# Will this change to a Trainium2 kernel pass its check?

The kernel runs 3 model parts in a row (pythia, gemma, granited) on the 8 cores of one Trainium2 chip. It is written with Tile and Bass and kept as a source tree under src/, which a build step joins into one file. The check builds it, runs it in the instruction-level simulator with the race detector on, and compares the outputs with a reference. The source before the change passes.

## The change

~~~diff
--- a/src/common/plan.py
+++ b/src/common/plan.py
@@ -64,8 +64,9 @@
     "granited: kv_raw kv s0 small s1 s2 s3 s4 s5 s6 const recv act xm gain recv2 xt",
     "gemma: down1 hid3 wo zr out mine tok first xs x1,"
     "granited: kv_raw kv s0 small s1 s2 s3 s4 s5 s6 s7 const recv act xm gain recv2 xt",
-    "gemma: out tok first xs x1, granited: kv_raw kv s0 small s1 s2 s3 s4 s5 s6 s7 s8 s9 rows s10 s11 s12 s13 s14 const"
+    "gemma: out mine tok first xs x1, granited: kv_raw kv s0 small s1 s2 s3 s4 s5 s6 s7 s8 s9 s10 s12 s13 s14 const"
     " recv act xm gain recv2 xt, shared: shared",
+    "granited: kv_raw kv s0 small s1 s2 s3 s4 s5 s6 s7 s8 s9 rows s10 s11 s12 s13 s14 const recv act xm gain recv2 xt",
 )
 BANKS = {
     "pythia": {
@@ -76,10 +77,11 @@
     "gemma": {
         "xT": (0, 1, 6), "k": (2,), "v": (3,), "rot": (7,), "q": (4, 5),
         "scores": (2, 7, 6, 6), "probs": (3, 1, 1, 1), "mix": (3, 7, 7, 7),
-        "gain": (0, 2), "warm": (4, 5, 5, 5), "row": (1,), "y": (2, 3), "mean_y": (0,), "mean_x": (6,), "x1T": (0, 7),
-        "r2": (6,), "unit": (4, 5, 2, 3), "unit_relay": (2, 3, 4, 5, 0, 1), "down": (6, 7), "mean_z": (0,),
+        "gain": (0, 2), "warm": (4, 5, 5, 5), "row": (*9 * (1,), 4, 4, 4), "y": (2, 3), "mean_y": (0,), "mean_x": (6,), "x1T": (0, 7),
+        "r2": (6,), "unit": (4, 5, 2, 3), "unit_relay": (2, 3, 4, 5, 0, 1), "mean_z": (4,),
+        "down": (6, 7, 6, 7, 5, 0, 5, 0),
     },
-    "granited": {"s": (6,), "kt": (5, 0), "mm": (1, 2, 3), "small": (4,)},
+    "granited": {"s": (6,), "kt": (5, 0, 5, 0, 6, 7, 6, 7, 5, 0, 5, 0), "mm": (1, 2, 3), "small": (4,)},
 }
 def check():
     for line in LIVE:
--- a/src/gemma/down.py
+++ b/src/gemma/down.py
@@ -1,48 +1,43 @@
 from src.common.base import ALU, F32, P
 from src.common.exchange import open_block, row_halves
 from src.common.handover import store
-from src.common.matmul import accumulate
+from src.common.matmul import accumulating
 from src.common.vector import add_scaled, times
 from src.gemma.config import COLS, D, NG, NT
 from src.gemma.consts import row_gain
 from src.gemma.oproj import my_share, scale, share
 from src.gemma.plan import allocate_down
+NEXT = 32
+STEP = 6
 ORDER = [(r, g, j) for some in (range(3), (3,)) for g in range(NG) for r in some for j in range(3)]
 def partial(k, t, half):
-    z = k.bank("down", [P, COLS])
-    accumulate(k.nc, z[:], [(k.hid[t, g][:, r, j, :], k.w_down[9 * r + 3 * g + j][half]) for r, g, j in ORDER])
-    return z
+    return [(k.hid[t, g][:, r, j, :], k.w_down[9 * r + 3 * g + j][half]) for r, g, j in ORDER]
 def product(k, t):
     nc, send, z = k.nc, k.z_send[t % 2], k.zg[t % 2]
-    nc.scalar.copy(send[:], partial(k, t, 0)[:])
+    steps = range(STEP - 1, len(ORDER), STEP)
+    ps = k.bank("down", [P, COLS])
+    yield from accumulating(nc, ps[:], partial(k, t, 0), steps)
+    nc.scalar.copy(send[:], ps[:])
     k.ex_out.to_mate(lambda rank: k.z_recv[t][:], lambda rank: send[:], k.z_recv[t])
-    nc.vector.tensor_tensor(out=z[:], in0=partial(k, t, 1)[:], in1=k.z_recv[t][:], op=ALU.add)
+    ps = k.bank("down", [P, COLS])
+    yield from accumulating(nc, ps[:], partial(k, t, 1), steps)
+    nc.vector.tensor_tensor(out=z[:], in0=ps[:], in1=k.z_recv[t][:], op=ALU.add)
     my_share(k, t, "z", z[:])
-    k.last_part = times(nc, z[:], z[:], k.g_m2[:])
+    times(nc, z[:], z[:], k.g_m2[:])
 def finish(k, t):
     add_scaled(k.nc, k.out_mine[t][:], k.zg[t % 2][:], scale(k, t, "z"), k.x1[:, t, :])
-    rows = k.out_rows[t]
-    if t:
-        k.ex_out.root(rows, k.out_mine[t][:], lambda rank: rows[:, rank, :])
-    else:
-        k.ex_out.all_gather(row_halves(lambda rank, part: rows[part, rank, :], k.out_mine[t]), rows, 32)
+    rows, mine, n = k.out_rows[t], k.out_mine[t], 0 if t else NEXT
+    if n:
+        k.ex_out.all_gather(row_halves(lambda rank, part: rows[part, rank, :], mine[0:n]), rows[0:n], n // 2)
+    k.ex_out.root(rows[n:P], mine[n:P], lambda rank: rows[n:P, rank, :])
 def store_tile(k, t):
     store(k, k.nc.sync, slice(P * t, P * t + P), slice(0, D), k.out_rows[t][:].rearrange("p r c -> p (r c)"))
 def next_rows(k):
-    return k.out_rows[0][0:32].rearrange("p r c -> p (r c)")[:, 0:2048]
-def down(k):
+    return k.out_rows[0][0:NEXT].rearrange("p r c -> p (r c)")[:, 0:2048]
+def begin(k):
     k.map.free("xs")
     k.g_m2 = row_gain(k, k.map.tile("xs", "g_m2", [P, COLS], F32), 1)
     allocate_down(k)
-    k.ex_out = open_block(k, "gemma_out", [k.rows["z"], *k.z_recv, *k.out_rows], 3 * NT, 6)
-    for t in range(NT):
-        product(k, t)
-        share(k, t, "z")
-        if t:
-            finish(k, t - 1)
-        else:
-            k.ex_hid.settle()
-        yield
-def finish_last(k):
-    finish(k, NT - 1)
+    k.ex_out = open_block(k, "gemma_out", [k.rows["z"], *k.z_recv, *k.out_rows], 3 * NT + 1, 6)
+    return [product(k, t) for t in range(NT)]
 
--- a/src/granited/attention.py
+++ b/src/granited/attention.py
@@ -37,11 +37,10 @@
                 out = ps[32 * j : 32 * j + 32, c, 0:129]
                 blockwise(k.nc, out, qx[rows, lo : lo + 32], kt[rows, b, 0:129], i == 0, i == 7)
     return ps
-def projections(k, l, xt, gain, wkv, beside_norm):
+def projections(k, l, xt, gain, wkv):
     v, s, c = k.nc.vector, k.nc.scalar, k.const
     g = gram(k, xt)
     xg, parts = scaled_input(k, xt, gain, g, BATCH)
-    wkv = beside_norm() or wkv
     (wq,) = of(k, l, "wq")
     ps, ms = qkv_matmuls(k, xg, wq, wkv, lambda: mean_square(k, parts, c["ones"][:]))
     r = rstd(k, ms)
@@ -88,11 +87,12 @@
                     first, last = (cc, h, i) == (0, 0, 0), (cc, h, i) == (1, 1, 3)
                     blockwise(k.nc, mix[32 * j : 32 * j + 32, :], probs, values, first, last)
     return mix
-def attention(k, l, xt, gain, wkv, beside_norm=lambda: None):
+def attention(k, l, xt, gain, wkv):
     v, s, t = k.nc.vector, k.nc.scalar, k.nc.tensor
-    qkv, r = projections(k, l, xt, gain, wkv, beside_norm)
+    qkv, r = projections(k, l, xt, gain, wkv)
     s_ps = scores(k)
     vx = new_values(k, qkv, r)
+    behind(k, l, "scores")
     bias, sums, pn, tot, rinv, pr = (small(k, name, 1) for name in ("bias", "sums", "pn", "tot", "rinv", "pr"))
     row_shift(k.nc, bias[:], s_ps[:, :, 0:129])
     p = act(k, "p", [128, 2, 128])
@@ -116,6 +116,5 @@
     k.loads.advance(gate)
     mg = k.recv["mg", l % 2]
     k.ex.all_gather(lambda rank: [(mg[64 * g0 : 64 * g0 + 64, rank, :], send[:, g0, :]) for g0 in range(2)], mg, 32)
-    behind(k, l, "mix")
     return mg
 
--- a/src/granited/layers.py
+++ b/src/granited/layers.py
@@ -9,37 +9,34 @@
 from src.granited.keys import BLOCKS, join_kv, key_blocks
 from src.granited.mlp import down, mlp
 from src.granited.residual import add_and_gather, finish, open_output, project_out, transpose_own
-def constants(k):
+def prepare(k):
     build_early(k)
     build_patterns(k)
     zero_backgrounds(k)
-def prepare(k):
-    constants(k)
     k.gains = transpose_rows(k, k.gain_rows[:], "const", "gains")
+    build_rotations(k)
+    build_late(k)
     yield
     key_blocks(k, 0, BLOCKS[:2])
-    yield
     key_blocks(k, 0, BLOCKS[2:])
+    k.loads.advance()
+    k.wkv = join_kv(k, 0)
 def take_input(k, x):
-    own_columns(k, k.own[:], x, OWN)
-    k.xt = transpose_rows(k, x, "xt", "xt_in")
     k.gain_a = gain_tile(k, "g_a", 0)
-def first_attention(k):
     k.ex = open_block(k, "granited", list(k.recv.values()), 4 * LAYERS - 1, 2)
     k.nc.scalar.preload_act_table(ACTF.Sqrt)
-    def beside_norm():
-        wkv = join_kv(k, 0)
-        build_rotations(k)
-        return wkv
-    mg = attention(k, 0, k.xt, k.gain_a, None, beside_norm)
+    k.xt = transpose_rows(k, x, "xt", "xt_in")
+    own_columns(k, k.own[:], x, OWN)
+def first_layer(k):
+    mg = attention(k, 0, k.xt, k.gain_a, k.wkv)
     k.xr = transpose_own(k)
-    build_late(k)
-    return mg
+    behind_attention(k, 0, mg)
 def layer(k, l):
     gain = gain_tile(k, "g_a", l)
     wkv = join_kv(k, l)
     behind_attention(k, l, attention(k, l, k.xt, gain, wkv))
 def behind_attention(k, l, mg):
+    behind(k, l, "mix")
     gain = gain_tile(k, "g_m", l)
     ps = project_out(k, l, mg)
     k.xr = add_and_gather(k, ps, k.xr, k.recv["xm", l % 2])
@@ -47,12 +44,14 @@
     if l == LAYERS - 1:
         open_output(k)
     hg = mlp(k, l, k.recv["xm", l % 2], gain)
+    behind(k, l, "hid")
     if l + 1 < LAYERS:
         key_blocks(k, l + 1, BLOCKS[:2])
     ps = down(k, l, hg)
     if l + 1 < LAYERS:
         k.xt = k.recv["xa", l % 2]
         k.xr = add_and_gather(k, ps, k.xr, k.xt)
+        behind(k, l, "out")
         key_blocks(k, l + 1, BLOCKS[2:])
     else:
         finish(k, ps, k.xr)
--- a/src/granited/loads.py
+++ b/src/granited/loads.py
@@ -2,7 +2,7 @@
 from src.common.stream import Batches, Load, whole
 from src.granited.config import E, HID, KCH, LAYERS, OWN
 from src.granited.plan import place
-PLAN = (2, 3, 3, 0, 1, 0, 1, 1, 2, 3, 3, 3, 3, 3, 3, 2)
+PLAN = (2, 3, 3, 1, 1, 1, 2, 5, 2, 3, 3, 3, 2, 2)
 def tile(k, name, layer, shape):
     region = place(name, layer)
     k.map.free(region)
--- a/src/granited/plan.py
+++ b/src/granited/plan.py
@@ -6,7 +6,7 @@
 SLOTS = (
     (0, 1, 2, 3, 4, 5, 6, 0, 1, 2),
     (3, 7, 4, 5, 6, 0, 1, 2, 8, 9),
-    (10, 11, 12, 13, 14, 3, 7, 4, 5, 6),
+    (10, 12, 13, 14, 11, 3, 7, 4, 5, 6),
 )
 def place(name, layer):
     return f"s{SLOTS[layer][UNITS.index(name)]}"
--- a/src/schedule.py
+++ b/src/schedule.py
@@ -2,15 +2,16 @@
 from src.common.relay import Relay
 from src.gemma import loads as gemma_loads
 from src.gemma import plan as gemma_plan
-from src.gemma.down import down, finish_last, next_rows, store_tile
+from src.gemma.down import begin as down_begin, finish, next_rows, store_tile
 from src.gemma.gate_up import later_groups
 from src.gemma.heads import first_pair, first_tile, fold_gains, k_and_v, open_kv, second_pair
 from src.gemma.middle import first_group, late_attention
+from src.gemma.oproj import share
 from src.granited import loads as granited_loads
 from src.granited import plan as granited_plan
 from src.granited.config import LAYERS
 from src.granited.consts import load_small
-from src.granited.layers import behind_attention, first_attention, layer, prepare, take_input
+from src.granited.layers import first_layer, layer, prepare, take_input
 from src.pythia import loads as pythia_loads
 from src.pythia import plan as pythia_plan
 from src.pythia.down import down as pythia_down
@@ -57,25 +58,29 @@
     load_small(k)
     k.loads.advance()
     later_groups(g, k.loads.advance)
-    tiles, steps = down(g), prepare(k)
-    run(tiles, 1)
-    k.loads.advance(g.last_part)
+    k.loads.advance()
+    (p0, p1, p2, p3), steps = down_begin(g), prepare(k)
+    run(p0)
+    g.ex_hid.settle()
     run(steps, 1)
-    run(tiles, 1)
-    run(steps, 1)
-    k.loads.advance(g.last_part)
-    store_tile(g, 0)
-    run(tiles, 1)
+    run(p1, 2)
+    share(g, 0, "z")
+    run(p1, 4)
     run(steps)
-    k.loads.advance(g.last_part)
-    store_tile(g, 1)
-    run(tiles)
-    k.loads.advance(g.last_part)
+    finish(g, 0)
+    run(p1)
     take_input(k, next_rows(g))
-    k.behind_send[0, "mix"] = [lambda: finish_last(g)]
-    k.behind_send[0, "x"], k.behind_send[1, "mix"] = [lambda: store_tile(g, 2)], [lambda: store_tile(g, 3)]
-    behind_attention(k, 0, first_attention(k))
-    g.ex_out.settle()
+    k.behind_send = {
+        (0, "scores"): [lambda: share(g, 1, "z"), lambda: run(p2, 1)],
+        (0, "mix"): [lambda: run(p2, 4), lambda: finish(g, 1), lambda: run(p2, 1), lambda: store_tile(g, 0)],
+        (0, "x"): [lambda: run(p2)],
+        (0, "hid"): [lambda: run(p3, 1), lambda: share(g, 2, "z"), lambda: run(p3, 5), lambda: store_tile(g, 1)],
+        (0, "out"): [lambda: run(p3, 4), lambda: finish(g, 2), lambda: run(p3), k.loads.advance],
+        (1, "scores"): [lambda: share(g, 3, "z")],
+        (1, "mix"): [lambda: finish(g, 3), lambda: store_tile(g, 2)],
+        (1, "hid"): [lambda: store_tile(g, 3), g.ex_out.settle],
+    }
+    first_layer(k)
     return k
 def schedule(program, ins, outs):
     p = pythia_stages(program, ins["pythia"], outs[0])
~~~

## Review

The unit names map to regions by SLOTS. Which names stand in UNITS, and which other tiles does the granited plan allocate?

~~~text
$ cat -n src/granited/plan.py | sed -n '1,80p'
1	from src.common.arena import Map
2	from src.common.base import F32
3	from src.common.layer import Layer
4	from src.granited.config import BATCH, D, KCH, KT_PITCH, LAYERS, OWN
5	UNITS = ("kc", "wq", "vc", "wo", "wgu0", "wgu1", "wgu2", "wgu3", "wd0", "wd1")
6	SLOTS = (
7	    (0, 1, 2, 3, 4, 5, 6, 0, 1, 2),
8	    (3, 7, 4, 5, 6, 0, 1, 2, 8, 9),
9	    (10, 11, 12, 13, 14, 3, 7, 4, 5, 6),
10	)
11	def place(name, layer):
12	    return f"s{SLOTS[layer][UNITS.index(name)]}"
13	def begin(program, ins, out):
14	    k = Layer(program, Map(program.arena, "granited"), ins, out)
15	    m, c, k.streamed, k.behind_send = k.map, {}, {}, {}
16	    k.gain_rows = m.tile("gain_rows", "gain_rows", [2 * LAYERS, D])
17	    for name, shape in (
18	        ("kt", [BATCH, KT_PITCH]), ("angles", [2, 32]), ("mask", [BATCH]), ("ones", [128]),
19	        ("rot_q0", [128]), ("rot_q1", [128]), ("rot_k", [128]),
20	        ("qx", [BATCH * 32 + 32]), ("ptx", [4, 16 * 32 + 32]), ("keep", [2, 64]),
21	        ("swap", [2, 2, 32]), ("full", [128]), ("rep_m", [4, BATCH]),
22	    ):
23	        c[name] = m.tile("const", name, [128] + shape)
24	    c["wide"], c["one"] = m.tile("const", "wide", [1, 2, 4, 32]), m.tile("const", "one", [1, 1])
25	    c["cs"] = m.tile("const", "cos_sin", [128, 2], F32)
26	    k.own = m.tile("const", "x_own", [BATCH, OWN])
27	    k.const = c
28	    k.recv = {}
29	    for name, region, shape in (
30	        ("mg", "recv", [8, 2 * BATCH]), ("xm", "xm", [KCH, BATCH]), ("hg", "recv", [2, KCH * BATCH]),
31	        ("xa", "recv2", [KCH, BATCH]),
32	    ):
33	        for l in range(2):
34	            k.recv[name, l] = m.tile(region, f"{name}_{l}", [128] + shape)
35	    return k
~~~

The granited plan does not show what the free and tile calls of Map do. How does the arena place a tile in a region?

~~~text
$ cat -n src/common/arena.py | sed -n '1,80p'
1	from src.common.base import BF16, BYTES, F32
2	from src.common.plan import ALIGN, BANKS, REGIONS, check
3	BANK_BYTES = 2048
4	def tile_bytes(shape, dtype):
5	    size = BYTES[dtype]
6	    for n in shape[1:]:
7	        size *= n
8	    return (size + ALIGN - 1) // ALIGN * ALIGN
9	def by_slice(steps, tiles):
10	    return [(tile, i) for (a, b), tile in zip(steps, tiles) for i in range(b - a)]
11	class Arena:
12	    def __init__(self, sbuf, psum):
13	        check()
14	        self.sbuf, self.psum, self.made = sbuf, psum, 0
15	    def bank(self, n, shape, dtype=F32, name="ps"):
16	        self.made += 1
17	        return self.psum.tile(list(shape), dtype, name=f"{name}_{self.made}", offset=n * BANK_BYTES)
18	class Map:
19	    def __init__(self, arena, layer):
20	        self.arena, self.regions, self.banks = arena, REGIONS[layer], BANKS.get(layer, {})
21	        self.used, self.turns = dict.fromkeys(self.regions, 0), {}
22	        self.calls = dict.fromkeys(self.banks, 0)
23	    def _reserve(self, region, name, size):
24	        start, room = self.regions[region]
25	        at = self.used[region]
26	        assert at + size <= room, (region, name, at, size, room)
27	        self.used[region] = at + size
28	        return start + at
29	    def tile(self, region, name, shape, dtype=BF16):
30	        at = self._reserve(region, name, tile_bytes(shape, dtype))
31	        return self.arena.sbuf.tile(list(shape), dtype, name=name, offset=at)
32	    def tiles(self, region, name, n, shape, dtype=BF16):
33	        return [self.tile(region, f"{name}{i}", shape, dtype) for i in range(n)]
34	    def turn(self, region, name, shape, dtype=BF16, n=2):
35	        size = tile_bytes(shape, dtype)
36	        if (region, name) not in self.turns:
37	            self.turns[region, name] = [self._reserve(region, name, n * size), size, 0]
38	        at, room, count = ring = self.turns[region, name]
39	        assert size <= room, (region, name, size, room)
40	        ring[2] += 1
41	        return self.arena.sbuf.tile(list(shape), dtype, name=name, offset=at + count % n * room)
42	    def free(self, *regions):
43	        for region in regions:
44	            self.used[region] = 0
45	            for key in [k for k in self.turns if k[0] == region]:
46	                del self.turns[key]
47	    def bank(self, use, shape, dtype=F32):
48	        banks = self.banks[use]
49	        n = banks[self.calls[use] % len(banks)]
50	        self.calls[use] += 1
51	        return self.arena.bank(n, shape, dtype, use)
~~~

The one generator of the down stage in schedule.py is to be replaced by one generator per tile. What do share, my_share and scale do in the gemma oproj file, and which tiles and banks do they use?

~~~text
$ cat -n src/gemma/oproj.py | sed -n '1,80p'
1	from src.common.base import P
2	from src.common.matmul import accumulating, transposed
3	from src.common.norms import gain, rstd_pow, square_sum
4	from src.common.vector import add_scaled, times
5	from src.gemma.config import COLS, EPS, ROOT_D
6	MEANS = "yxz"
7	def my_share(k, t, n, values):
8	    i = MEANS.index(n)
9	    square_sum(k.nc, values, k.junk[:, 0 : values.shape[1]], ROOT_D, k.tok[t]["mine"][:, i : i + 1])
10	def share(k, t, n):
11	    nc, i = k.nc, MEANS.index(n)
12	    ps = k.bank("row", [1, P])
13	    nc.tensor.matmul(ps[:], k.tok[t]["mine"][:, i : i + 1], k.consts.ident32[:], start=True, stop=True)
14	    row = k.row[n][32 * t : 32 * t + 1, :]
15	    nc.scalar.copy(row, ps[:])
16	    block = k.ex_out if n == "z" else k.ex_mix
17	    block.everyone(k.rows[n][32 * t : 32 * t + 8, :], row, "R p q -> S (R p) q")
18	def output_projection(k, t):
19	    y = k.bank("y", [P, COLS])
20	    yield from accumulating(k.nc, y[:], [(k.mixT[t][:, i // 2, i % 2, :], k.wo[:, i, :]) for i in range(16)], (7,))
21	    my_share(k, t, "y", y[:])
22	    times(k.nc, k.yg[t][:], y[:], k.g_a2[:])
23	def scale(k, t, n):
24	    nc, eight = k.nc, slice(32 * t, 32 * t + 8)
25	    ps = k.bank("mean_" + n, [P, 1])
26	    nc.tensor.matmul(ps[:], k.rows[n][eight, :], k.consts.ones32[eight, 0:1], start=True, stop=True)
27	    r = k.tok[t]["r"][:, 2 * MEANS.index(n) : 2 * MEANS.index(n) + 2]
28	    nc.vector.tensor_scalar_add(r[:, 0:1], ps[:], EPS)
29	    rstd_pow(k, r[:, 1:2], r[:, 0:1])
30	    return r[:, 1:2]
31	def residual(k, t):
32	    r = scale(k, t, "y")
33	    add_scaled(k.nc, k.x1[:, t, :], k.yg[t][:], r, k.xs[:, t, :])
34	    my_share(k, t, "x", k.x1[:, t, :])
35	def mlp_input(k, t):
36	    nc = k.nc
37	    main = k.x1[:, t, 0:256].rearrange("p (m j) -> p j m", j=2)
38	    rest = k.x1[:, t, 256:288].rearrange("p (m j) -> p j m", j=2)
39	    ps = transposed(k, "x1T", [P, 2, P], [main[:, j, :] for j in range(2)])
40	    ps_rest = transposed(k, "x1T", [16, 2, P], [rest[:, j, :] for j in range(2)])
41	    a, b = k.x1T[t]
42	    for j in range(2):
43	        gain(nc, "dve", a[:, j, :], ps[:, j, :], k.gm[:, j : j + 1])
44	    k.ex_h.everyone(k.h_main[t][:].rearrange("p (R j) q -> p R j q", j=2), a[:], "R p j q -> S p R j q")
45	    for j in range(2):
46	        k.last_x1T = nc.vector.tensor_scalar_mul(b[:, j, :], ps_rest[:, j, :], k.gr[:, j : j + 1])
47	    k.ex_h.everyone(k.h_rest[t][:], b[:], "R i j q -> S (R i) j q")
48	def mlp_scale(k, t):
49	    r = scale(k, t, "x")
50	    yield
51	    gain(k.nc, "dve", k.diag[:], k.consts.ident32[:], r)
52	    yield
53	    ps = k.bank("r2", [P, P])
54	    k.nc.tensor.matmul(ps[:], k.consts.ones32[:], k.diag[:], start=True, stop=True)
55	    k.nc.vector.tensor_copy(k.r2[:, t, :], ps[:])
~~~

The exchange blocks are opened with numbers such as 3 * NT and 6. How does open_block bound and count the exchanges, and how does to_mate wait?

~~~text
$ cat -n src/common/exchange.py | sed -n '1,80p'
1	import concourse.bass as bass
2	from src.common.base import GROUP, N_CORES
3	from src.common.routes import BY_XOR, TO_ROOT, arms, engines, route
4	RING = 59
5	class Exchange:
6	    def __init__(self, tc):
7	        self.tc, self.blocks = tc, []
8	def open_block(k, name, outs, arrivals, lanes):
9	    blocks = k.exchange.blocks
10	    blocks.append(Block(k.exchange.tc, name, outs, arrivals, lanes, first=not blocks))
11	    return blocks[-1]
12	class Block:
13	    def __init__(self, tc, name, outs, arrivals, lanes, first):
14	        self.tc = tc
15	        n = RING if first else arrivals + lanes
16	        self.block = tc.collective(replica_groups=GROUP, shared_outs=[o[:] for o in outs], sems=n, stream=name)
17	        self.cc = self.block.__enter__()
18	        slots = list(self.cc.sems)[n - arrivals - lanes :]
19	        self.arrivals, self.lanes = slots[:arrivals], slots[arrivals:]
20	        self.unread = []
21	        self.expected = {}
22	    def arrival(self):
23	        sem = self.arrivals.pop(0)
24	        self.expected[id(sem)] = 0
25	        return sem
26	    def landed(self, sem, acquire):
27	        return self.cc.wait_inc(sem, self.expected.pop(id(sem)), acquire=[a[:] for a in acquire])
28	    def _lane(self):
29	        lane = self.lanes.pop(0)
30	        self.lanes.append(lane)
31	        while any(u[0] is lane for u in self.unread):
32	            self.settle_oldest()
33	        return lane
34	    def settle_oldest(self):
35	        lane = self.unread[0][0]
36	        mine = [u for u in self.unread if u[0] is lane]
37	        self.unread = [u for u in self.unread if u[0] is not lane]
38	        count = sum(u[1] for u in mine)
39	        sources = [source for u in mine for source in u[2]]
40	        self.cc.wait_inc(lane, count, acquire_for_writing=sources, block_collective=True)
41	    def settle(self, keep=0):
42	        while len(self.unread) > keep:
43	            self.settle_oldest()
44	    def release(self, tile):
45	        while any(source.tensor.name == tile[:].tensor.name for u in self.unread for source in u[2]):
46	            self.settle_oldest()
47	    def _sent(self, lane, count, sources):
48	        if self.block is not None:
49	            self.block.__exit__(None, None, None)
50	            self.block = None
51	        self.unread.append((lane, count, sources))
52	    def broadcast(self, dst, src, to=None, **pattern):
53	        arrived, lane = to or self.arrivals.pop(0), self._lane()
54	        inc = self.cc.remote_dma_broadcast_einops(dst, src, remote_sem=arrived, local_sem=lane, **pattern)
55	        self._sent(lane, self.tc.nc.gpsimd.remote_dma_broadcast_local_sem_inc, [src])
56	        if to is None:
57	            self.cc.wait_inc(arrived, inc, acquire=[dst])
58	        else:
59	            self.expected[id(to)] += inc
60	    def everyone(self, dst, src, pattern):
61	        self.broadcast(dst, src, repeat=pattern)
62	    def direct(self, sends, landing, packets=None):
63	        arrived, lane = self.arrivals.pop(0), self._lane()
64	        due, sent = [], set()
65	        for rank, chip in arms(self.tc):
66	            due = due or arriving(sends, chip)
67	            mine = [(route(chip[rank], chip[to], mask), chip[to], dst, src) for to, mask, dst, src in sends(rank, chip)]
68	            self.cc.remote_dma_fused([transfer(*one, arrived, packets) for one in mine], local_sem=lane)
69	            sent.add(sum(engines(mask) for mask, *_ in mine))
70	            if len(set(due)) > 1 and due[rank]:
71	                self.cc.wait_inc(arrived, due[rank], acquire=[landing[:]])
72	        (count,) = sent
73	        self._sent(lane, count, [src for *_, src in mine])
74	        if len(set(due)) == 1:
75	            self.cc.wait_inc(arrived, due[0], acquire=[landing[:]])
76	    def to_mate(self, dst, src, landing):
77	        self.direct(lambda rank, chip: [(rank ^ 1, None, dst(rank), src(rank))], landing)
78	    def pair(self, slots, src, landing):
79	        two = lambda rank: ((rank ^ 1, 0x00FF), (rank, 0xFF00))
80	        self.direct(lambda rank, chip: [(to, mask, slots[rank & 1], src) for to, mask in two(rank)], landing)
~~~

The gemma_out block needs 4 mate exchanges, 4 shares and 5 finish sends, 13 = 3 * 4 + 1, which matches the arrivals. How do root, all_gather and row_halves handle partial rows such as rows[32:P] and mine[0:32]?

~~~text
$ cat -n src/common/exchange.py | sed -n '80,150p'
80	        self.direct(lambda rank, chip: [(to, mask, slots[rank & 1], src) for to, mask in two(rank)], landing)
81	    def to_half(self, halves, landing, packets, turn):
82	        def sends(rank, chip):
83	            some = range(rank // 4, N_CORES, 2)
84	            pairs = [(to, BY_XOR[chip[to].pnc ^ chip[rank].pnc ^ turn & 1]) for to in some]
85	            return [(to, 1 << e, *half) for to, two in pairs for e, half in zip(two, halves(rank))]
86	        self.direct(sends, landing, packets)
87	    def root(self, dst, src, slot):
88	        n = src.shape[0] // 8
89	        def sends(rank, chip):
90	            mask = [e for e in range(16) if TO_ROOT[rank // 4] >> e & 1]
91	            return [(0, 1 << e, slot(rank)[n * i : n * i + n], src[n * i : n * i + n]) for i, e in enumerate(mask)]
92	        self.direct(sends, dst, n)
93	    def all_to_all(self, halves, landing, packets):
94	        def sends(rank, chip):
95	            pairs = [(to, BY_XOR[chip[to].pnc ^ chip[rank].pnc]) for to in range(N_CORES)]
96	            return [(to, 1 << e, *half) for to, two in pairs for e, half in zip(two, halves(rank, to))]
97	        self.direct(sends, landing, packets)
98	    def all_gather(self, halves, landing, packets):
99	        self.all_to_all(lambda rank, to: halves(rank), landing, packets)
100	def arriving(sends, chip):
101	    due = [0] * N_CORES
102	    for sender in range(N_CORES):
103	        for to, mask, *_ in sends(sender, chip):
104	            due[to] += engines(route(chip[sender], chip[to], mask))
105	    return due
106	def transfer(mask, to, dst, src, arrived, packets):
107	    there = bass.Dst(dst, rid=to.rid, pnc=to.pnc, write_sem=arrived.sem)
108	    if packets is None:
109	        return bass.RemoteDMATransfer(dma_engine_mask=mask, srcs=[src], dsts=[there])
110	    form = bass.DmaForm("packet", rows=packets)
111	    return bass.RemoteDMATransfer(dma_engine_mask=mask, pieces=[([bass.Src(src)], [there])], forms=[form])
112	def row_halves(place, src):
113	    n = src.shape[0] // 2
114	    return lambda rank: [(place(rank, rows), src[rows]) for rows in (slice(0, n), slice(n, 2 * n))]
~~~

The diff edits the behind hooks in granited attention. Where exactly do they stand, and what else shares the vector, scalar and tensor engines there?

~~~text
$ cat -n src/granited/attention.py | sed -n '1,80p'
1	from src.common.base import ACTF, ALU, BF16, F32
2	from src.common.matmul import accumulate, blockwise
3	from src.common.order import apart
4	from src.common.softmax import exp_rows, row_shift
5	from src.common.vector import add_scaled
6	from src.granited.config import BATCH, E, GRP, KCH
7	from src.granited.loads import of
8	from src.granited.norm import gram, mean_square, rstd, scaled_input, small
9	def behind(k, l, what):
10	    for step in k.behind_send.get((l, what), ()):
11	        step()
12	def act(k, name, shape, dtype=BF16):
13	    return k.map.turn("act", name, shape, dtype, n=1)
14	def qkv_matmuls(k, xg, wq, wkv, between):
15	    ps = k.bank("mm", [128, 3, BATCH])
16	    for c in range(KCH):
17	        for j in range(2):
18	            w = wq[:, c, 128 * j : 128 * j + 128]
19	            blockwise(k.nc, ps[:, j, :], w, xg[:, c, :], c == 0 and j == 0, c == KCH - 1)
20	    mid = between()
21	    accumulate(k.nc, ps[:, 2, :], [(wkv[:, c, :], xg[:, c, :]) for c in range(KCH)], first=False, skip_group_check=True)
22	    return ps, mid
23	def rotate(k, qkv):
24	    ps = k.bank("mm", [128, GRP, BATCH])
25	    ps_k = k.bank("small", [128, BATCH])
26	    for g in range(GRP):
27	        blockwise(k.nc, ps[:, g, :], k.const[f"rot_q{g % 2}"][:], qkv[:, g // 2, :], g == 0, True)
28	    k.last_rotated = accumulate(k.nc, ps_k[:], [(k.const["rot_k"][:], qkv[:, 2, :])])
29	    return ps, ps_k
30	def scores(k):
31	    qx, kt, ps = k.const["qx"], k.const["kt"], k.bank("s", [128, 2, 512])
32	    for i in range(8):
33	        for j in range(4):
34	            for c in range(2):
35	                b, rows = 8 * j + i, slice(64 * c, 64 * c + 64)
36	                lo = 32 * b - 4 * i
37	                out = ps[32 * j : 32 * j + 32, c, 0:129]
38	                blockwise(k.nc, out, qx[rows, lo : lo + 32], kt[rows, b, 0:129], i == 0, i == 7)
39	    return ps
40	def projections(k, l, xt, gain, wkv, beside_norm):
41	    v, s, c = k.nc.vector, k.nc.scalar, k.const
42	    g = gram(k, xt)
43	    xg, parts = scaled_input(k, xt, gain, g, BATCH)
44	    wkv = beside_norm() or wkv
45	    (wq,) = of(k, l, "wq")
46	    ps, ms = qkv_matmuls(k, xg, wq, wkv, lambda: mean_square(k, parts, c["ones"][:]))
47	    r = rstd(k, ms)
48	    qkv = act(k, "qkv", [128, 3, BATCH])
49	    s.copy(qkv[:], ps[:])
50	    s.preload_act_table(ACTF.Exp)
51	    rot, rot_k = rotate(k, qkv)
52	    if l == 0:
53	        k.loads.advance(k.last_rotated)
54	    v.tensor_mul(
55	        c["qx"][:, 0 : 32 * BATCH].rearrange("p (b f) -> p b f", f=32)[:, :, 0:GRP],
56	        rot[:].rearrange("p g b -> p b g"), r[:].unsqueeze(2).to_broadcast([128, BATCH, GRP]),
57	    )
58	    v.tensor_mul(c["kt"][:, :, 128:129], rot_k[:].unsqueeze(2), r[:].unsqueeze(2))
59	    return qkv, r
60	def new_values(k, qkv, r):
61	    vrep = act(k, "vrep", [128, BATCH, GRP])
62	    spread = lambda t: t.unsqueeze(2).to_broadcast([64, BATCH, GRP])
63	    k.nc.gpsimd.tensor_mul(vrep[64:128], spread(qkv[64:128, 2, :]), spread(r[64:128, :]))
64	    vx = k.bank("small", [128, E], BF16)
65	    k.nc.tensor.transpose(vx[:], vrep[64:128].rearrange("p b g -> p (b g)"), k.consts.ident[64:128, 64:128])
66	    return vx
67	def spread_probs(k, p):
68	    v, s, t, ident, ptx = k.nc.vector, k.nc.scalar, k.nc.tensor, k.consts.ident, k.const["ptx"]
69	    blocks = ptx[:, :, 0 : 16 * 32].rearrange("p a (b f) -> p a b f", f=32)
70	    for cc in range(2):
71	        pt = k.bank("mm", [128, 2, 128], BF16)
72	        for h in range(2):
73	            for b2 in range(2):
74	                t.transpose(pt[64 * b2 : 64 * b2 + 64, h, :], p[:, cc, 64 * h : 64 * h + 64], ident[:])
75	        src = pt[:].rearrange("p h (b x g) -> p h b x g", x=2, g=GRP)
76	        even = v.tensor_copy(blocks[0:64, 2 * cc : 2 * cc + 2, :, 0:4], src[0:64, :, :, 0])
77	        odd = s.copy(blocks[64:128, 2 * cc : 2 * cc + 2, :, 4:8], src[64:128, :, :, 1])
78	        apart(k.tc, odd, even, "one PSUM bank, but different quadrants")
79	def value_matmuls(k, vc):
80	    ptx, mix = k.const["ptx"], k.bank("mm", [128, E])
~~~

With 4 shares each for y and x, z share 1 is row call 10, moved from bank 1 to bank 4, the bank that new_values takes for vx before the new scores hook. Is vx still read after that hook?

~~~text
$ cat -n src/granited/attention.py | sed -n '79,122p'
79	def value_matmuls(k, vc):
80	    ptx, mix = k.const["ptx"], k.bank("mm", [128, E])
81	    for cc in range(2):
82	        for h in range(2):
83	            for i in range(4):
84	                for j in range(4):
85	                    b1, c4 = 4 * j + i, 2 * h + cc
86	                    lo = 32 * b1 - 8 * i
87	                    probs, values = ptx[:, 2 * cc + h, lo : lo + 32], vc[:, b1, E * c4 : E * c4 + E]
88	                    first, last = (cc, h, i) == (0, 0, 0), (cc, h, i) == (1, 1, 3)
89	                    blockwise(k.nc, mix[32 * j : 32 * j + 32, :], probs, values, first, last)
90	    return mix
91	def attention(k, l, xt, gain, wkv, beside_norm=lambda: None):
92	    v, s, t = k.nc.vector, k.nc.scalar, k.nc.tensor
93	    qkv, r = projections(k, l, xt, gain, wkv, beside_norm)
94	    s_ps = scores(k)
95	    vx = new_values(k, qkv, r)
96	    bias, sums, pn, tot, rinv, pr = (small(k, name, 1) for name in ("bias", "sums", "pn", "tot", "rinv", "pr"))
97	    row_shift(k.nc, bias[:], s_ps[:, :, 0:129])
98	    p = act(k, "p", [128, 2, 128])
99	    exp_rows(k.nc, p[:], s_ps[:, :, 0:128], bias[:], total=sums[:])
100	    exp_rows(k.nc, pn[:], s_ps[:, 0, 128:129], bias[:])
101	    spread_probs(k, p)
102	    v.tensor_add(tot[:], sums[:], pn[:])
103	    v.reciprocal(rinv[:], tot[:])
104	    v.tensor_mul(pr[:], pn[:], rinv[:])
105	    vxp = act(k, "vxp", [128, E], F32)
106	    v.tensor_scalar(out=vxp[:], in0=vx[:], scalar1=pr[:], scalar2=None, op0=ALU.mult)
107	    s.preload_act_table(ACTF.Sqrt)
108	    mix = value_matmuls(k, *of(k, l, "vc"))
109	    mixn = act(k, "mixn", [128, E])
110	    add_scaled(k.nc, mixn[:], mix[:], rinv[:], vxp[:])
111	    mt = k.bank("mm", [64, 128], BF16)
112	    gate = t.transpose(mt[:], mixn[:], k.consts.ident[:])
113	    send = k.map.turn("act", "mix_send", [64, 2, 2 * BATCH])
114	    by_group = mt[:].rearrange("p (b g1 g0) -> p g0 g1 b", g1=2, g0=2)
115	    v.tensor_copy(send[:].rearrange("p g0 (g1 b) -> p g0 g1 b", g1=2), by_group)
116	    k.loads.advance(gate)
117	    mg = k.recv["mg", l % 2]
118	    k.ex.all_gather(lambda rank: [(mg[64 * g0 : 64 * g0 + 64, rank, :], send[:, g0, :]) for g0 in range(2)], mg, 32)
119	    behind(k, l, "mix")
120	    return mg
~~~

The vx tile sits in bank 4 and is read at attention.py line 106; the share row tile would be allocated between. How does a tile pool with a fixed offset treat a new tile that overlaps a tile which is used again later?

~~~text
$ grep -rnE 'overlap|offset=|released|release|deadlock' docs
(library or docs, not printed)
~~~

The grep pointed to docs/trainium-docs/programming-models/02-tile.md line 48, on hand-placed tiles. What happens to a tile that is read after a later tile has been written on its bytes, as for vx and the row tile in bank 4?

~~~text
$ cat -n docs/trainium-docs/programming-models/02-tile.md | sed -n '29,85p'
(library or docs, not printed)
~~~

The docs say the first write of a hand-placed tile waits for the last use of earlier tiles on its bytes, so the row matmul waits for the read of vx at line 106. Which scheduler setting does the kernel choose, program order or free choice?

~~~text
$ grep -rnE 'manual|schedul|TileContext|priority|in_order|program_order' src
src/main.py:5:from src.schedule import schedule
src/main.py:14:        tc.manual_schedule(),
src/main.py:16:        schedule(Program(tc, sbuf, psum), by_layer, outs)
src/schedule.py:80:def schedule(program, ins, outs):
src/common/order.py:4:    tc.add_manual_dep(later, earlier.ins.name, mybir.DependencyInfo(kind, mybir.DependencyReason.DATA), reason=why)
~~~

The order of instructions on one engine decides whether the row copy on scalar can block the exponentials. What do the docs say about the scheduling order of Tile and about manual_schedule?

~~~text
$ grep -rnE 'manual_schedule|program order|scheduler|Deadlock detected' docs/trainium-docs/programming-models/02-tile.md
(library or docs, not printed)
~~~

main.py line 14 opens manual_schedule without an engine list, and 02-tile.md line 184 says that every engine then keeps the written order; by line 206 the compile ends in a deadlock when an instruction waits for a pool slot and nothing frees that slot except an instruction written behind it on its own engine. The count of share calls that precede z share 1 in the row bank list depends on the middle stage. Which tiles does src/gemma/middle.py pass to share for y and x?

~~~text
$ cat -n src/gemma/middle.py | sed -n '1,80p'
1	from src.common.base import P
2	from src.common.exchange import open_block
3	from src.common.order import run
4	from src.gemma.config import NT
5	from src.gemma.consts import column_gains
6	from src.gemma.gate_up import gate_up, send_hidden
7	from src.gemma.heads import attend
8	from src.gemma.oproj import mlp_input, mlp_scale, output_projection, residual, share
9	from src.gemma.plan import allocate_hidden
10	from src.gemma.qkv import project_q, rotate_k
11	def late_attention(k):
12	    column_gains(k)
13	    q2, q3 = (project_q(k, t) for t in (2, 3))
14	    a2, a3 = (attend(k, t) for t in (2, 3))
15	    o0, o1 = (output_projection(k, t) for t in range(2))
16	    run(q2, 2)
17	    run(o0)
18	    run(k.rot1)
19	    rotate_k(k, 1)
20	    run(q2, 1)
21	    share(k, 0, "y")
22	    run(q2)
23	    run(o1, 1)
24	    run(a2, 1)
25	    run(o1)
26	    run(a2, 1)
27	    run(q3, 2)
28	    share(k, 1, "y")
29	    run(a2, 1)
30	    run(q3, 1)
31	    residual(k, 0)
32	    run(q3)
33	    run(a2)
34	    mlp_input(k, 0)
35	    run(a3, 1)
36	    residual(k, 1)
37	    run(a3, 1)
38	    share(k, 0, "x")
39	    mlp_input(k, 1)
40	    run(a3)
41	def first_group(k):
42	    allocate_hidden(k, range(NT))
43	    k.ex_hid = open_block(k, "gemma_hid", list(k.hid.values()), 12, 5)
44	    o2, o3 = (output_projection(k, t) for t in (2, 3))
45	    s0, s1, s2, s3 = (mlp_scale(k, t) for t in range(NT))
46	    u0, u1, u2 = (gate_up(k, 0, t, t) for t in range(3))
47	    run(u0, 1)
48	    run(o2)
49	    share(k, 1, "x")
50	    run(u0, 1)
51	    share(k, 2, "y")
52	    run(o3)
53	    run(u0, 1)
54	    residual(k, 2)
55	    share(k, 3, "y")
56	    run(s0, 2)
57	    mlp_input(k, 2)
58	    run(u1, 1)
59	    run(s0)
60	    run(u0)
61	    share(k, 2, "x")
62	    residual(k, 3)
63	    run(u1, 1)
64	    run(s1, 2)
65	    mlp_input(k, 3)
66	    share(k, 3, "x")
67	    k.loads.advance(k.last_x1T)
68	    send_hidden(k, 0, 0, 0)
69	    run(u1, 1)
70	    run(s1)
71	    run(u1)
72	    send_hidden(k, 0, 1, 1)
73	    run(u2, 2)
74	    run(s2, 2)
75	    run(u2, 1)
76	    run(s3, 1)
77	    for block in (k.ex_kv, k.ex_mix, k.ex_h):
78	        block.settle()
79	    k.map.free("x1T")
80	    k.hid_mine += k.map.tiles("x1T", "hid_mine_", 2, [P, 3, P])
~~~

middle.py answers the count: lines 21 to 66 make 4 y shares and 4 x shares, so z share 0 is row call 9 (bank 1) and z share 1 is call 10 (bank 4). vx lies in bank 4 too. Does the build find the wait cycle that this implies?

## Verdict

1. The change moves the gemma z shares 1, 2 and 3 into granited layers and gives row the banks 9 * (1,), 4, 4, 4. middle.py makes 8 y and x shares, so z share 0 takes bank 1 and z share 1 takes bank 4.
2. attention writes vx into small, bank 4 (new_values, attention.py line 64), and reads it at line 106. The new scores hook between them runs share(g, 1, "z"). Before, no hook stood there and row was bank 1.
3. 02-tile.md line 48: the row matmul, the first write, waits for the last use of vx. The scalar copy of oproj.py line 15 waits for that matmul.
4. main.py line 14 keeps the written order per engine (02-tile.md line 184). The copy stands on scalar ahead of exp_rows, likely scalar, whose pn feeds pr, needed at line 106. On PE, the matmul stands ahead of the transposes of line 74; the vector copy of line 76 needs them and stands ahead of line 106. Either path closes a cycle. Line 206 names a deadlock for the case that nothing frees the awaited pool slot except an instruction written behind the waiting one on its own engine; this cycle crosses engines, so the same result is likely.
5. The exchange count 13 matches 4 mates, 4 shares and 5 finish sends. The cycle weighs most: deadlock.

Forecast: deadlock.

## The check

~~~text
tile_stack_pythia_gemma_granited.py: 50 modules, 2521 lines
E   concourse.bass_interp.DeadlockException: Deadlock detected!
E   Tile wd1_0_13133 (needed by I-17578, InstRemoteWaitInc from src/common/stream.py:26) is waiting for a slot of tag 'offset=8192 bytes=8192 bufs=1 align_bytes=32' of pool 'sbuf' (bufs=1); all of that tag's slots are held by vc_0_10926.
E   Tile row_205_13020 (needed by I-13021, InstMatmult from src/gemma/oproj.py:13) is waiting for a slot of tag 'offset=8192 bytes=2048 bufs=1 align_bytes=32' of pool 'psum' (bufs=1); all of that tag's slots are held by small_204_13018.
E   If the tiles on a line above must be live at the same time, raise bufs= for their tag or give some of them another tag.
E   If tiles on the same bytes must be live at the same time, give one of them other bytes, for example with offset= or a larger ring window.
Core 0 deadlocked waiting for tile slot wd1_0_13133 (space=SB, bytes=1048576, tag=Some("offset=8192 bytes=8192 bufs=1 align_bytes=32_sbuf_95")) in I-17578
Core 0 deadlocked waiting for tile slot row_205_13020 (space=PSUM, bytes=262144, tag=Some("offset=8192 bytes=2048 bufs=1 align_bytes=32_psum_98")) in I-13021
(cores stuck: [0]; every core's waits and its program are in check.log)
1 failed
~~~

## Finding the cause

The message answers the question: the build stops, and row_205 waits for bank 4 held by small_204, as line 13 of oproj.py asks for it. Does a row bank that no open tile holds at the three hooks cure this?

The scheduler says that row_205, needed by the matmul of src/gemma/oproj.py:13, waits for psum offset 8192, which is bank 4 (4 * 2048), held by small_204. small_204 is vx, taken in attention.py by new_values just before the new scores hook. The hook runs share(g, 1, "z"), row call 10, and the changed BANKS entry (*9 * (1,), 4, 4, 4) puts it in bank 4. vx is read after the hook, behind instructions that follow the share in the written order of scalar and PE, so the wait is a cycle. The wait of wd1_0 for vc_0 is likely a consequence, since the value matmuls that read vc stand behind the stalled share. The same would occur at (1, "scores").

~~~diff
--- a/src/common/plan.py
+++ b/src/common/plan.py
@@ -77,7 +77,7 @@
     "gemma": {
         "xT": (0, 1, 6), "k": (2,), "v": (3,), "rot": (7,), "q": (4, 5),
         "scores": (2, 7, 6, 6), "probs": (3, 1, 1, 1), "mix": (3, 7, 7, 7),
-        "gain": (0, 2), "warm": (4, 5, 5, 5), "row": (*9 * (1,), 4, 4, 4), "y": (2, 3), "mean_y": (0,), "mean_x": (6,), "x1T": (0, 7),
+        "gain": (0, 2), "warm": (4, 5, 5, 5), "row": (*9 * (1,), 0, 0, 0), "y": (2, 3), "mean_y": (0,), "mean_x": (6,), "x1T": (0, 7),
         "r2": (6,), "unit": (4, 5, 2, 3), "unit_relay": (2, 3, 4, 5, 0, 1), "mean_z": (4,),
         "down": (6, 7, 6, 7, 5, 0, 5, 0),
     },
~~~

The kernel likely builds. At the three shares bank 0 is idle: p2 and p3 open it only in their second halves, and the kt banks of layer 0 are emptied before. The load of s11 over mine ahead of the settle remains open and could still fail as a race.

~~~text
tile_stack_pythia_gemma_granited.py: 50 modules, 2521 lines
Relative error of output 0 in the simulator: 3.905e-03
Relative error of output 1 in the simulator: 6.814e-03
Relative error of output 2 in the simulator: 7.996e-03
1 passed
~~~

## Why

The new hook at (0, "scores") runs share(g, 1, "z") between new_values, which takes vx in PSUM bank 4, and the read of vx at line 106 of src/granited/attention.py. The new row list in src/common/plan.py puts this tenth row tile in bank 4 too. That read needs pn and follows the vector copy of line 76, both written behind the share. Tile's scheduler stopped the build: row_205 waited for the slot held by small_204. With only the last three row entries changed from 4 to 0, the check passed, hooks kept; the runs do not isolate which later instruction closed the cycle.

The build failed with a row tile opened on vx's bank between the taking of vx and its read; it held with no share in that interval, as before the change, and with the share there on bank 0.

Read before the verdict: src/granited/plan.py:1-80, src/common/arena.py:1-80, src/gemma/oproj.py:1-80, src/common/exchange.py:1-80, src/common/exchange.py:80-150, src/granited/attention.py:1-80, src/granited/attention.py:79-122, docs/trainium-docs/programming-models/02-tile.md:29-85, src/gemma/middle.py:1-80.
